# Will this change to a Trainium2 kernel pass its check?

The kernel runs 3 model parts in a row (amd135, samvit, qwen05) on the 8 cores of one Trainium2 chip. It is written with Tile and Bass and kept as a source tree under src/, which a build step joins into one file. The check builds it, runs it in the instruction-level simulator with the race detector on, and compares the outputs with a reference. The source before the change passes.

## The change

~~~diff
--- a/src/amd135/feed.py
+++ b/src/amd135/feed.py
@@ -33,7 +33,7 @@
     nc, s, sb = k.nc, k.s, k.sb
     outproj.mix_operand(k, nc.scalar.copy, nc.scalar.wait_ge, 0)
     outproj.mix_operand(k, nc.scalar.copy, nc.scalar.wait_ge, 1)
-    nc.scalar.wait_ge(s.summed, 2)
+    nc.scalar.wait_ge(s.widened, 2)
     norm.square(k, sb.x[:], sb.hid[:].rearrange("p a f -> p (a f)")[:, 0:768], st)
     nc.scalar.wait_ge(s.scaled, 1)
     for n in range(PIECES):
@@ -43,17 +43,16 @@
     mlp.hid_out(k, PIECES - 1)
 def dve(k, st, gain, last):
     nc, s, sb = k.nc, k.s, k.sb
-    for i in range(2):
-        nc.vector.wait_ge(s.joined, i + 1)
-        outproj.residual(k, i, i, s.summed, sb.xn)
+    outproj.add_residual(k, sb.xn, (0, 1), s.joined, 1, s.summed)
     for i in range(2):
         norm.gain_blocks(k, sb.hT2, gain, i, 2 + i)
+    outproj.add_residual(k, sb.x, (0, 1), s.joined, 1, s.widened)
     nc.vector.wait_ge(s.scaled, 1)
     for n in range(PIECES):
         mlp.gate_times_up(k, n, st[:, 4:5])
-    for i, bank in enumerate(DOWN):
-        nc.vector.wait_ge(s.down_done, 2 * (PIECES - 1) + i + 1)
-        outproj.residual(k, bank, i, s.summed_f, sb.xb, not last)
+    outproj.add_residual(k, sb.xb, DOWN, s.down_done, 2 * PIECES - 1, s.next_in)
+    if not last:
+        outproj.add_residual(k, sb.x, DOWN, s.down_done, 2 * PIECES - 1, s.next_x)
 def run(k, layer, w, loads, last):
     s, sb, bank = k.s, k.sb, k.whole
     st, gain = sb.stats_m, sb.gains[:, GAIN_M[layer] : GAIN_M[layer] + 6]
@@ -61,7 +60,7 @@
         (s.mix_flipped, 2): [sb.mixF[:], sb.mixH[:]],
         (s.mix_ready, 2): [],
         (s.joined, 2): [sb.mixT[:], w["o"][:]],
-        (s.summed, 2): [], (s.cleared, 1): [sb.kq[:]],
+        (s.summed, 2): [], (s.widened, 2): [], (s.cleared, 1): [sb.kq[:]],
         (s.squared, 1): [], (s.scaled, 1): [sb.minus_half[:]], (s.pool_step, 3): [],
         (s.flipped, 2): [sb.xn[:]],
         (s.operand, 2): [sb.gains[:]],
@@ -72,8 +71,10 @@
         (s.hid_flipped, PIECES): [sb.hid[:], sb.tables[:]],
         (s.hid_ready, PIECES): [bank[4], bank[5]],
         (s.down_done, 2 * PIECES): [w[6 + 3 * n][:] for n in range(PIECES)] + [sb.hidT[:]],
-        (s.summed_f, 2): [sb.x[:], sb.xb[:], bank[6], bank[7]],
+        (s.next_in, 2): [sb.x[:], sb.xb[:], bank[6], bank[7]],
     }
+    if not last:
+        done[(s.next_x, 2)] = [sb.x[:], bank[6], bank[7]]
     with k.tc.tile_critical(name=f"amd{layer}_feed", done=done):
         pe(k, w, loads)
         act(k, st)
--- a/src/common/outproj.py
+++ b/src/common/outproj.py
@@ -33,13 +33,10 @@
                 p, at = row
                 last = nc.tensor.matmul(out, lhsT=sb.ones[p : p + 1, :], rhs=sb.rows[p : p + 1, at + c.start : at + c.stop], start=False, stop=True)
             last.then_inc(s.joined, 1)
-def residual(k, bank, i, signal, narrow=None, wide=True):
+def add_residual(k, out, banks, ready, first, signal):
     nc, x = k.nc, k.sb.x
-    c = slice(384 * i, 384 * i + 384)
-    ps = k.banks[bank][:, 0:384]
-    if narrow is not None:
-        last = nc.vector.tensor_tensor(narrow[:, c], ps, x[:, c], OP.add)
-    if wide:
-        last = nc.vector.tensor_tensor(x[:, c], ps, x[:, c], OP.add)
-    last.then_inc(signal, 1)
+    for i, bank in enumerate(banks):
+        c = slice(384 * i, 384 * i + 384)
+        nc.vector.wait_ge(ready, first + i)
+        nc.vector.tensor_tensor(out[:, c], k.banks[bank][:, 0:384], x[:, c], OP.add).then_inc(signal, 1)
 
--- a/src/common/signals.py
+++ b/src/common/signals.py
@@ -3,7 +3,7 @@
     "squared scaled pool_step flipped operand "
     "projected evacuated turn_step turned split heads_out values_out "
     "scored maxed rowed row_copied spread raised mixed inverted normed cleared "
-    "mix_flipped mix_ready joined summed summed_f gate_done up_done bent bent_twice hid_done hid_flipped hid_ready down_done "
+    "mix_flipped mix_ready joined summed widened next_in next_x gate_done up_done bent bent_twice hid_done hid_flipped hid_ready down_done "
     "down_step centered aggregated"
 ).split()
 RING = 16
--- a/src/samvit/feed.py
+++ b/src/samvit/feed.py
@@ -41,10 +41,8 @@
         nc.scalar.activation(sb.hid[:, n % 2, :], k.banks[EXPAND[n % 2][0]], ACT.Gelu_apprx_tanh).then_inc(s.hid_done, 1)
 def dve(k, st, gain, bias):
     nc, s, sb = k.nc, k.s, k.sb
-    for i in range(2):
-        nc.vector.wait_ge(s.joined, i + 1)
-        outproj.residual(k, i, i, s.summed)
-    nc.vector.wait_ge(s.summed, 2)
+    outproj.add_residual(k, sb.x, (0, 1), s.joined, 1, s.widened)
+    nc.vector.wait_ge(s.widened, 2)
     norm.moments(k, sb.x, st)
     norm.center(k, sb.x, sb.xn, st)
     for i in range(2):
@@ -53,9 +51,7 @@
         nc.vector.wait_ge(s.hid_flipped, n + 1)
         ps = k.banks[FLIP[n % 2]][:, 0:256].bitcast(BF)
         nc.vector.tensor_copy(sb.hidT[:, n % 3].rearrange("p b t -> p (b t)"), ps).then_inc(s.hid_ready, 1)
-    for i, bank in enumerate(DOWN):
-        nc.vector.wait_ge(s.down_done, 2 * (PIECES - 1) + i + 1)
-        outproj.residual(k, bank, i, s.summed_f, sb.xb, False)
+    outproj.add_residual(k, sb.xb, DOWN, s.down_done, 2 * PIECES - 1, s.next_in)
 def run(k, w, loads):
     s, sb, bank = k.s, k.sb, k.whole
     st = sb.stats_m
@@ -64,7 +60,7 @@
         (s.mix_flipped, 2): [sb.mixF[:], sb.mixH[:]],
         (s.mix_ready, 2): [],
         (s.joined, 2): [sb.mixT[:], w["o"][:]],
-        (s.summed, 2): [],
+        (s.widened, 2): [],
         (s.aggregated, 2): [], (s.squared, 1): [], (s.scaled, 1): [sb.minus_half[:]], (s.pool_step, 1): [],
         (s.centered, 2): [st[:]],
         (s.flipped, 2): [sb.xn[:]],
@@ -74,7 +70,7 @@
         (s.hid_flipped, PIECES): [sb.hid[:], sb.tables[:]],
         (s.hid_ready, PIECES): [bank[4], bank[5]],
         (s.down_done, 2 * PIECES): [w[5 + 2 * n][:] for n in range(PIECES)] + [sb.hidT[:], sb.rows[:], sb.ones[:]],
-        (s.summed_f, 2): [sb.x[:], sb.xb[:], bank[6], bank[7]],
+        (s.next_in, 2): [sb.x[:], sb.xb[:], bank[6], bank[7]],
     }
     with k.tc.tile_critical(name="sam_feed", done=done):
         stream.refill(k, loads, done)
~~~

## Review

Nothing has been printed yet beyond the diff, which splits the residual addition into separate passes and renames semaphores. What do the pe, act, dve and run functions of the amd135 feed block look like before the change?

~~~text
$ cat -n src/amd135/feed.py | sed -n '1,80p'
1	from src.common import attention, mlp, norm, outproj, stream
2	from src.common.mlp import DOWN, EXPAND
3	from src.amd135.config import EPS, GAIN_M, PIECES, WIDTH
4	def pe(k, w, loads):
5	    s, sb = k.s, k.sb
6	    outproj.flip_full(k)
7	    outproj.join(k, w["o"], (0, 1, 2, 3))
8	    outproj.flip_half(k)
9	    outproj.join(k, w["o"], (4, 5), None)
10	    for i in range(2):
11	        k.nc.tensor.wait_ge(s.summed, i + 1)
12	        norm.flip_blocks(k, sb.xn, i, 2 + i)
13	    def both(n):
14	        for i, signal in enumerate((s.gate_done, s.up_done)):
15	            stream.arrived(k, w, 4 + 3 * n + i, loads)
16	            mlp.expand(k, n, w[4 + 3 * n + i], EXPAND[n % 2][i], signal, n == 0 and i == 0)
17	    def down(n):
18	        stream.arrived(k, w, 6 + 3 * n, loads)
19	        mlp.contract(k, n, w[6 + 3 * n], n == PIECES - 1)
20	    both(0)
21	    both(1)
22	    mlp.flip_hid(k, 0)
23	    both(2)
24	    down(0)
25	    mlp.flip_hid(k, 1)
26	    both(3)
27	    mlp.flip_hid(k, 2)
28	    down(1)
29	    down(2)
30	    mlp.flip_hid(k, 3)
31	    down(3)
32	def act(k, st):
33	    nc, s, sb = k.nc, k.s, k.sb
34	    outproj.mix_operand(k, nc.scalar.copy, nc.scalar.wait_ge, 0)
35	    outproj.mix_operand(k, nc.scalar.copy, nc.scalar.wait_ge, 1)
36	    nc.scalar.wait_ge(s.summed, 2)
37	    norm.square(k, sb.x[:], sb.hid[:].rearrange("p a f -> p (a f)")[:, 0:768], st)
38	    nc.scalar.wait_ge(s.scaled, 1)
39	    for n in range(PIECES):
40	        mlp.bend_gate(k, n, st[:, 3:4])
41	        if n:
42	            mlp.hid_out(k, n - 1)
43	    mlp.hid_out(k, PIECES - 1)
44	def dve(k, st, gain, last):
45	    nc, s, sb = k.nc, k.s, k.sb
46	    for i in range(2):
47	        nc.vector.wait_ge(s.joined, i + 1)
48	        outproj.residual(k, i, i, s.summed, sb.xn)
49	    for i in range(2):
50	        norm.gain_blocks(k, sb.hT2, gain, i, 2 + i)
51	    nc.vector.wait_ge(s.scaled, 1)
52	    for n in range(PIECES):
53	        mlp.gate_times_up(k, n, st[:, 4:5])
54	    for i, bank in enumerate(DOWN):
55	        nc.vector.wait_ge(s.down_done, 2 * (PIECES - 1) + i + 1)
56	        outproj.residual(k, bank, i, s.summed_f, sb.xb, not last)
57	def run(k, layer, w, loads, last):
58	    s, sb, bank = k.s, k.sb, k.whole
59	    st, gain = sb.stats_m, sb.gains[:, GAIN_M[layer] : GAIN_M[layer] + 6]
60	    done = {
61	        (s.mix_flipped, 2): [sb.mixF[:], sb.mixH[:]],
62	        (s.mix_ready, 2): [],
63	        (s.joined, 2): [sb.mixT[:], w["o"][:]],
64	        (s.summed, 2): [], (s.cleared, 1): [sb.kq[:]],
65	        (s.squared, 1): [], (s.scaled, 1): [sb.minus_half[:]], (s.pool_step, 3): [],
66	        (s.flipped, 2): [sb.xn[:]],
67	        (s.operand, 2): [sb.gains[:]],
68	        (s.gate_done, PIECES): [w[4 + 3 * n][:] for n in range(PIECES)],
69	        (s.up_done, PIECES): [w[5 + 3 * n][:] for n in range(PIECES)] + [sb.hT2[:]],
70	        (s.bent, PIECES): [], (s.bent_twice, PIECES): [],
71	        (s.hid_done, PIECES): [sb.gated[:], st[:], bank[0], bank[2]],
72	        (s.hid_flipped, PIECES): [sb.hid[:], sb.tables[:]],
73	        (s.hid_ready, PIECES): [bank[4], bank[5]],
74	        (s.down_done, 2 * PIECES): [w[6 + 3 * n][:] for n in range(PIECES)] + [sb.hidT[:]],
75	        (s.summed_f, 2): [sb.x[:], sb.xb[:], bank[6], bank[7]],
76	    }
77	    with k.tc.tile_critical(name=f"amd{layer}_feed", done=done):
78	        pe(k, w, loads)
79	        act(k, st)
80	        norm.scale(k, st, WIDTH, EPS, True)
~~~

The lines show dve running the gain blocks after the two residual sums and act waiting on summed before the square; the change puts a second read of banks 0 and 1 after the gain blocks. Which banks does mlp.expand write, and which waits stand in front of that write?

~~~text
$ cat -n src/common/mlp.py | sed -n '1,80p'
1	from src.common.kinds import ACT, BF, OP
2	EXPAND, FLIP, DOWN = ((0, 1), (2, 3)), (4, 5), (6, 7)
3	def expand(k, n, w, bank, signal, first_waits, row=None):
4	    nc, sb, s = k.nc, k.sb, k.s
5	    if n >= 2:
6	        nc.tensor.wait_ge(s.hid_done, n - 1)
7	    for b in range(6):
8	        if first_waits and b in (0, 3):
9	            nc.tensor.wait_ge(s.operand, 1 + b // 3)
10	        last = nc.tensor.matmul(k.banks[bank], lhsT=sb.hT2[:, b, :], rhs=w[:, b, :], start=b == 0, stop=b == 5 and row is None)
11	    if row is not None:
12	        p, c = row
13	        last = nc.tensor.matmul(k.banks[bank], lhsT=sb.ones[p : p + 1, :], rhs=sb.rows[p : p + 1, c : c + 512], start=False, stop=True)
14	    last.then_inc(signal, 1)
15	def flip_hid(k, n):
16	    nc, sb, s = k.nc, k.sb, k.s
17	    nc.tensor.wait_ge(s.hid_done, n + 1)
18	    if n >= 2:
19	        nc.tensor.wait_ge(s.hid_ready, n - 1)
20	    ps = k.banks[FLIP[n % 2]][:, 0:256].bitcast(BF)
21	    for b in range(4):
22	        last = nc.tensor.transpose(ps[:, b * 128 : b * 128 + 128], sb.hid[:, n % 2, b * 128 : b * 128 + 128], sb.ident)
23	    last.then_inc(s.hid_flipped, 1)
24	def contract(k, n, w, last_piece, row=None):
25	    nc, sb, s = k.nc, k.sb, k.s
26	    nc.tensor.wait_ge(s.hid_ready, n + 1)
27	    for i, bank in enumerate(DOWN):
28	        c = slice(i * 384, i * 384 + 384)
29	        for b in range(4):
30	            last = nc.tensor.matmul(
31	                k.banks[bank][:, 0:384], lhsT=sb.hidT[:, n % 3, b, :], rhs=w[:, b, c],
32	                start=n == 0 and b == 0, stop=last_piece and b == 3 and row is None,
33	            )
34	        if last_piece and row is not None:
35	            p, at = row
36	            last = nc.tensor.matmul(k.banks[bank][:, 0:384], lhsT=sb.ones[p : p + 1, :], rhs=sb.rows[p : p + 1, at + c.start : at + c.stop], start=False, stop=True)
37	        last.then_inc(s.down_done, 1)
38	def bend_gate(k, n, half_scale):
39	    nc, sb, s = k.nc, k.sb, k.s
40	    nc.scalar.wait_ge(s.gate_done, n + 1)
41	    if n >= 2:
42	        nc.scalar.wait_ge(s.hid_done, n - 1)
43	    nc.scalar.activation(sb.gated[:, n % 2, :], k.banks[EXPAND[n % 2][0]], ACT.Tanh, scale=half_scale).then_inc(s.bent, 1)
44	def hid_out(k, n):
45	    nc, sb, s = k.nc, k.sb, k.s
46	    nc.scalar.wait_ge(s.hid_flipped, n + 1)
47	    ps = k.banks[FLIP[n % 2]][:, 0:256].bitcast(BF)
48	    nc.scalar.copy(sb.hidT[:, n % 3].rearrange("p b t -> p (b t)"), ps).then_inc(s.hid_ready, 1)
49	def gate_times_up(k, n, half_square):
50	    nc, sb, s = k.nc, k.sb, k.s
51	    g, u = (k.banks[b] for b in EXPAND[n % 2])
52	    t = sb.gated[:, n % 2, :]
53	    nc.vector.wait_ge(s.bent, n + 1)
54	    nc.vector.scalar_tensor_tensor(t, t, 1.0, g, OP.add, OP.mult).then_inc(s.bent_twice, 1)
55	    nc.vector.wait_ge(s.bent_twice, n + 1)
56	    nc.vector.wait_ge(s.up_done, n + 1)
57	    if n >= 2:
58	        nc.vector.wait_ge(s.hid_flipped, n - 1)
59	    nc.vector.scalar_tensor_tensor(sb.hid[:, n % 2, :], t, half_square, u, OP.mult, OP.mult).then_inc(s.hid_done, 1)
~~~

Lines 2 to 10 of mlp.py, with feed.py line 16, show the first gate product writing bank EXPAND[0][0], which is 0, after operand reaches 1, so a late bank 0 read on dve is a first hazard. Which engine raises operand in norm.gain_blocks, and what do flip_blocks, square and scale wait on?

~~~text
$ cat -n src/common/norm.py | sed -n '1,80p'
1	from src.common.kinds import ACT, BF, OP
2	def square(k, x, junk, st):
3	    k.nc.scalar.activation(junk, x, ACT.Square, accum_out=st[:, 0:1]).then_inc(k.s.squared, 1)
4	def scale(k, st, width, eps, halves):
5	    nc, s, n = k.nc, k.s, st.shape[0]
6	    nc.gpsimd.wait_ge(s.squared, 1)
7	    nc.gpsimd.tensor_scalar(st[:, 1:2], st[:, 0:1], 1.0 / width, eps, OP.mult, OP.add).then_inc(s.pool_step, 1)
8	    nc.gpsimd.wait_ge(s.pool_step, 1)
9	    last = nc.gpsimd.tensor_tensor(st[:, 2:3], st[:, 1:2], k.sb.minus_half[0:n], OP.pow)
10	    if halves:
11	        last.then_inc(s.pool_step, 1)
12	        nc.gpsimd.wait_ge(s.pool_step, 2)
13	        nc.gpsimd.tensor_scalar(st[:, 3:4], st[:, 2:3], 0.5, None, OP.mult).then_inc(s.pool_step, 1)
14	        nc.gpsimd.wait_ge(s.pool_step, 3)
15	        last = nc.gpsimd.tensor_tensor(st[:, 4:5], st[:, 3:4], st[:, 2:3], OP.mult)
16	    last.then_inc(s.scaled, 1)
17	def flip_blocks(k, x, i, bank):
18	    ps = k.banks[bank].bitcast(BF)
19	    for b in range(3):
20	        c = (3 * i + b) * 128
21	        last = k.nc.tensor.transpose(ps[:, b * 128 : b * 128 + 128], x[:, c : c + 128], k.sb.ident)
22	    last.then_inc(k.s.flipped, 1)
23	def gain_blocks(k, hT, gain, i, bank):
24	    nc, s = k.nc, k.s
25	    nc.vector.wait_ge(s.flipped, i + 1)
26	    ps = k.banks[bank][:, 0:192].bitcast(BF).rearrange("p (b t) -> p b t", b=3)
27	    g = gain[:, 3 * i : 3 * i + 3].unsqueeze(2).to_broadcast([128, 3, 128])
28	    nc.vector.tensor_tensor(hT[:, 3 * i : 3 * i + 3, :], ps, g, OP.mult).then_inc(s.operand, 1)
29	def moments(k, x, st):
30	    nc, s = k.nc, k.s
31	    for i in range(2):
32	        nc.vector.bn_stats(st[:, 6 * i : 6 * i + 6], x[:, 384 * i : 384 * i + 384]).then_inc(s.aggregated, 1)
33	    nc.vector.wait_ge(s.aggregated, 2)
34	    nc.vector.bn_aggr(st[:, 12:14], st[:, 0:12]).then_inc(s.squared, 1)
35	def deviation_scale(k, st, eps):
36	    nc, s = k.nc, k.s
37	    nc.gpsimd.wait_ge(s.squared, 1)
38	    nc.gpsimd.tensor_scalar(st[:, 14:15], st[:, 13:14], eps, None, OP.add).then_inc(s.pool_step, 1)
39	    nc.gpsimd.wait_ge(s.pool_step, 1)
40	    nc.gpsimd.tensor_tensor(st[:, 15:16], st[:, 14:15], k.sb.minus_half[:], OP.pow).then_inc(s.scaled, 1)
41	def center(k, x, xn, st):
42	    nc, s = k.nc, k.s
43	    nc.vector.wait_ge(s.scaled, 1)
44	    for i in range(2):
45	        c = slice(384 * i, 384 * i + 384)
46	        nc.vector.tensor_scalar(xn[:, c], x[:, c], st[:, 12:13], st[:, 15:16], OP.subtract, OP.mult).then_inc(s.centered, 1)
47	def gain_bias_blocks(k, hT, gain, bias, i, bank):
48	    nc, s = k.nc, k.s
49	    nc.vector.wait_ge(s.flipped, i + 1)
50	    ps = k.banks[bank][:, 0:192].bitcast(BF)
51	    for b in range(3):
52	        n = 3 * i + b
53	        last = nc.vector.tensor_scalar(hT[:, n, :], ps[:, b * 128 : b * 128 + 128], gain[:, n : n + 1], bias[:, n : n + 1], OP.mult, OP.add)
54	    last.then_inc(s.operand, 1)
~~~

In norm.py lines 23 to 28 the vector engine raises operand; no wait on widened appears ahead of expand. The hazards are the bank 0 and 1 reads against expand, x against square, and the done bookkeeping of next_in and next_x. The source of expand shows operand as its wait for the first piece; stream.arrived stands ahead of it on the tensor engine in feed.py line 15. Does stream.arrived make the tensor engine wait on anything that the vector engine raises after the late additions to x?

~~~text
$ cat -n src/common/stream.py | sed -n '1,80p'
1	from src.common.arena import ring_piece
2	UNITS = (0, 3, 6, 9) + tuple(range(12, 36, 2))
3	class Piece:
4	    def __init__(self, k, name, place, shape, loads, unit=None):
5	        self.tensor = ring_piece(k.nc, k.arena, name, UNITS[place] if unit is None else unit, shape)
6	        self.place = place
7	        self.loads = [(cut(self.tensor), src) for cut, src in loads]
8	    def __getitem__(self, index):
9	        return self.tensor[index]
10	def rows_of(src):
11	    return src.rearrange("(b p) n -> p b n", p=128)
12	def whole(t):
13	    return t[:]
14	def head_rows(src):
15	    heads = src.rearrange("(j t e) n -> e j t n", j=4, t=3)
16	    return [
17	        (lambda t: t[0:64, 0:4, :], heads[:, :, 0, :]), (lambda t: t[64:128, 0:4, :], heads[:, :, 2, :]),
18	        (lambda t: t[0:64, 4:6, :], heads[:, 0:4:2, 1, :]), (lambda t: t[64:128, 4:6, :], heads[:, 1:4:2, 1, :]),
19	    ]
20	def start(k, name, loads):
21	    done = {}
22	    with k.tc.tile_critical(name=name, done=done):
23	        refill(k, loads, done)
24	def arrived(k, w, place, loads):
25	    if any(piece is w[place] for piece, _, _ in loads):
26	        k.nc.tensor.wait_ge(k.s.ring[w[place].place], 16 * len(w[place].loads))
27	def refill(k, loads, done):
28	    for piece, signal, count in loads:
29	        if signal is not None:
30	            k.nc.sync.wait_ge(signal, count)
31	        sem = k.s.ring[piece.place]
32	        for out, src in piece.loads:
33	            k.nc.sync.dma_start(out=out, in_=src).then_inc(sem, 16)
34	        done[(sem, 16 * len(piece.loads))] = [piece[:]]
~~~

Lines 24 to 34 of stream.py show arrived waiting on a ring semaphore whose load may wait for a signal. Expand indexes k.banks[0] and k.banks[1], but no line printed so far says where these banks lie. Which lines in src/ define banks and whole?

~~~text
$ grep -rnE 'banks *=|whole *=|banks=|whole=|psum|PSUM' src
src/schedule.py:58:    k = SimpleNamespace(tc=tc, nc=nc, ins=ins, outs=outs, arena=arena, sb=arena.sb, banks=arena.banks, whole=arena.whole, s=open_signals(tc))
src/common/arena.py:75:    twos = [nc.alloc_psum_tensor(f"banks{i}{i + 1}", [128, 1024], F32) for i in (0, 2)]
src/common/arena.py:76:    ones = [nc.alloc_psum_tensor(f"bank{i}", [128, 512], F32) for i in range(4, 8)]
src/common/arena.py:77:    banks = [t[:, c : c + 512] for t in twos for c in (0, 512)] + [t[:] for t in ones]
src/common/arena.py:78:    whole = [t[:] for t in twos for _ in range(2)] + [t[:] for t in ones]
src/common/arena.py:79:    return SimpleNamespace(base=base, total=total, start=start, sb=put, banks=banks, whole=whole)
~~~

Schedule line 58 binds banks to arena.banks, which arena.py lines 75 to 78 cut out of PSUM tensors. In which order do the sections run, and which loads belong to the two amd135 feeds?

~~~text
$ cat -n src/schedule.py | sed -n '52,110p'
52	    if between:
53	        between()
54	    feed()
55	def run(tc, ins, outs):
56	    nc = tc.nc
57	    arena = open_arena(nc)
58	    k = SimpleNamespace(tc=tc, nc=nc, ins=ins, outs=outs, arena=arena, sb=arena.sb, banks=arena.banks, whole=arena.whole, s=open_signals(tc))
59	    a0, a1, w = amd_loads.pieces(k, 0), amd_loads.pieces(k, 1), sam_loads.pieces(k)
60	    s = k.s
61	    def now(w, *places):
62	        return [(w[p], None, 0) for p in places]
63	    def heard(w, *places):
64	        first, *rest = places
65	        return [(w[first], s.scored, 1)] + now(w, *rest)
66	    def joined(w, *places):
67	        first, *rest = places
68	        return [(w[first], s.joined, 2)] + now(w, *rest)
69	    with tc.manual_schedule(engines=IN_ORDER):
70	        k.pid = nc.gpsimd.partition_id()
71	        k.odd = k.pid % 2
72	        prologue(k)
73	        stream.start(k, "stream", now(a0, *"kqvo"))
74	        transformer(
75	            k, lambda: amd_heads.run(k, 0, a0, []),
76	            lambda: amd_attend.run(k, 0, heard(a0, *range(4, 12))),
77	            lambda: amd_feed.run(k, 0, a0, joined(a0, 12, 13, 14, 15) + now(a1, *"kqvo"), False),
78	            beside=lambda cc: later_tables(k), between=lambda: consts.gains_to_columns(k, k.sb.gains_late, 38, 24, 5),
79	        )
80	        transformer(
81	            k, lambda: amd_heads.run(k, 1, a1, []),
82	            lambda: amd_attend.run(k, 1, heard(a1, *range(4, 12))),
83	            lambda: amd_feed.run(k, 1, a1, joined(a1, 12, 13, 14, 15) + now(w, *"kqvo"), True),
84	        )
85	        transformer(
86	            k, lambda: sam_heads.run(k, w, []),
87	            lambda: sam_attend.run(k, heard(w, 4, 5, 6, 7, 8, 9)),
88	            lambda: sam_feed.run(k, w, joined(w, *range(10, 16))),
89	            shared=[k.sb.gather], beside=lambda cc: exchange.gather_rows(k, cc, exchange.SLOTS, k.sb.xb[:]), between=lambda: store(k, outs[0]),
90	        )
91	    q = open_plan(k)
92	    qwen_load.weights(k, q)
93	    qwen.cache_transposes(k, q)
94	    qwen.share_input(k, q)
95	    with exchange.open_exchange(k, [k.sb.gather], 1) as cc:
96	        exchange.gather_rows(k, cc, 0, k.sb.xb[:])
97	    store(k, outs[1])
98	    qwen.qkv(k, q)
99	    qwen.own_tokens(k, q)
100	    qwen.attention(k, q)
101	    qwen.out_project(k, q)
102	    qwen.share_h(k, q)
103	    qwen.feed_forward(k, q)
104	    qwen.collect(k, q)
~~~

Schedule lines 73 to 77 load a0 pieces 4 to 11 during the attend section, so arrived places no wait ahead of the first expand. The critical section in feed.py takes a done dictionary of semaphores and tiles. Semaphores of the changed feed include next_in and next_x, and x is listed under both. Which pages of docs/ describe the rules of done?

~~~text
$ grep -rnE 'done=|done\b.*semaphore' docs
(library or docs, not printed)
~~~

The grep pointed to docs/trainium-docs/programming-models/02-tile.md lines 118 to 160. What does that range require of keys, counts, coverage and tiles under several keys?

~~~text
$ cat -n docs/trainium-docs/programming-models/02-tile.md | sed -n '116,166p'
(library or docs, not printed)
~~~

02-tile.md lines 118 to 164 say that Tile adds no waits between the instructions of a body and that a tile under several keys counts as finished when all are reached, so next_in with next_x is allowed. Whether a bank 0 read without a semaphore edge to the tensor engine's write is reported depends on the detector's rule. Among the docs lines printed so far, none states how the simulator compares two accesses to one PSUM bank. Which lines of lib/concourse define the race detector or its messages?

~~~text
$ grep -rnE 'race_detect|RaceDetect|detect_race|vector.clock race|[Dd]ata race' lib/concourse
(library or docs, not printed)
~~~

The race grep pointed to lib/concourse/race_detector.pyi. Does it compare accesses by clocks or by timing?

~~~text
$ cat -n lib/concourse/race_detector.pyi | sed -n '105,184p'
(library or docs, not printed)
~~~

The detector stub at lines 183 to 184 keeps engine clocks, so a missing semaphore edge likely counts. In samvit/feed.py, which engine steps sit between the widened sums and the first expand?

~~~text
$ cat -n src/samvit/feed.py | sed -n '1,60p'
1	from src.common import mlp, norm, outproj, stream
2	from src.common.kinds import ACT, BF
3	from src.common.mlp import DOWN, EXPAND, FLIP
4	from src.samvit.config import BIAS_M, EPS, GAIN_M, PIECES, ROW_UP, ROWS
5	def pe(k, w, loads):
6	    s, sb = k.s, k.sb
7	    outproj.flip_full(k)
8	    outproj.join(k, w["o"], (0, 1, 2, 3))
9	    outproj.flip_half(k)
10	    outproj.join(k, w["o"], (4, 5), ROWS["o"])
11	    for i in range(2):
12	        k.nc.tensor.wait_ge(s.centered, i + 1)
13	        norm.flip_blocks(k, sb.xn, i, 2 + i)
14	    def up(n):
15	        stream.arrived(k, w, 4 + 2 * n, loads)
16	        mlp.expand(k, n, w[4 + 2 * n], EXPAND[n % 2][0], s.up_done, n == 0, ROW_UP[n])
17	    def down(n):
18	        stream.arrived(k, w, 5 + 2 * n, loads)
19	        mlp.contract(k, n, w[5 + 2 * n], n == PIECES - 1, ROWS["down"])
20	    up(0)
21	    up(1)
22	    for n in range(3):
23	        mlp.flip_hid(k, n)
24	        up(n + 2)
25	        down(n)
26	    mlp.flip_hid(k, 3)
27	    up(5)
28	    mlp.flip_hid(k, 4)
29	    down(3)
30	    down(4)
31	    mlp.flip_hid(k, 5)
32	    down(5)
33	def act(k):
34	    nc, s, sb = k.nc, k.s, k.sb
35	    outproj.mix_operand(k, nc.scalar.copy, nc.scalar.wait_ge, 0)
36	    outproj.mix_operand(k, nc.scalar.copy, nc.scalar.wait_ge, 1)
37	    for n in range(PIECES):
38	        nc.scalar.wait_ge(s.up_done, n + 1)
39	        if n >= 2:
40	            nc.scalar.wait_ge(s.hid_flipped, n - 1)
41	        nc.scalar.activation(sb.hid[:, n % 2, :], k.banks[EXPAND[n % 2][0]], ACT.Gelu_apprx_tanh).then_inc(s.hid_done, 1)
42	def dve(k, st, gain, bias):
43	    nc, s, sb = k.nc, k.s, k.sb
44	    for i in range(2):
45	        nc.vector.wait_ge(s.joined, i + 1)
46	        outproj.residual(k, i, i, s.summed)
47	    nc.vector.wait_ge(s.summed, 2)
48	    norm.moments(k, sb.x, st)
49	    norm.center(k, sb.x, sb.xn, st)
50	    for i in range(2):
51	        norm.gain_bias_blocks(k, sb.hT2, gain, bias, i, 2 + i)
52	    for n in range(PIECES):
53	        nc.vector.wait_ge(s.hid_flipped, n + 1)
54	        ps = k.banks[FLIP[n % 2]][:, 0:256].bitcast(BF)
55	        nc.vector.tensor_copy(sb.hidT[:, n % 3].rearrange("p b t -> p (b t)"), ps).then_inc(s.hid_ready, 1)
56	    for i, bank in enumerate(DOWN):
57	        nc.vector.wait_ge(s.down_done, 2 * (PIECES - 1) + i + 1)
58	        outproj.residual(k, bank, i, s.summed_f, sb.xb, False)
59	def run(k, w, loads):
60	    s, sb, bank = k.s, k.sb, k.whole
~~~

In 02-tile.md the kernel's own duties begin at line 166, where the earlier range ended. Does that list treat two accesses inside a body on different engines, or on one engine, as ordered without a semaphore?

~~~text
$ cat -n docs/trainium-docs/programming-models/02-tile.md | sed -n '166,190p'
(library or docs, not printed)
~~~

02-tile.md lines 166 to 173 leave the order of a body's instructions against each other to the kernel's waits and drains, and samvit/feed.py keeps its wide sums ahead of moments. What remains decisive is the amd135 read of banks 0 and 1 behind the gain blocks, with operand as the wait inside expand for the first gate product; does the run report it?

## Verdict

1. In amd135 the change writes xn first (summed), runs both gain_blocks, and then adds banks 0 and 1 into x (widened). Before, both sums preceded gain_blocks on the vector engine.
2. Before: norm.py line 28 raised operand after the bank reads, so the operand wait in mlp.py lines 8 to 10 also protected banks 0 and 1.
3. Now: expand for gate 0 writes bank 0 at operand 1 and 2, and up 0 then writes bank 1. The x sums follow the operand increments. The pe lines wait on summed, not on widened; arrived adds no wait for a0 pieces 4 and 5, loaded in attend (schedule.py lines 76 and 77, stream.py lines 24 to 26). 02-tile.md says Tile adds no waits between the instructions of a body. The write and the read are unordered: this likely fires.
4. Square of x: act waits for widened 2, then squared and scaled order the later vector reads. Closed.
5. Samvit: the x sums stand before moments, center and operand. Closed.
6. next_in and next_x: x and banks 6 and 7 are under both keys, and a tile under several keys needs all of them. The counts are two each, and first is 2 * PIECES - 1 as in the old wait. Closed.
7. The detector keeps engine clocks, so it likely reports a data race on bank 0 or 1.

Forecast: data race.

## The check

~~~text
tile_stack_amd135_samvit_qwen05.py: 27 modules, 1358 lines
E   concourse.bass_interp.WorkerRaceCondition: Worker process crashed during simulation: 1 (exit code 1), 2 (exit code 1), 3 (exit code 1), 4 (exit code 1), 5 (exit code 1), 6 (exit code 1), 7 (exit code 1), 8 (exit code 1)
E   Worker 1 raised bass_rust.PsumBankConflict: PSUM bank conflict (core 0): DVE READ(banks01) and the earlier PE WRITE(banks01) both use PSUM bank 0, partitions 0-31, and nothing orders them: the earlier instruction is PE instruction #244 and engine DVE is only synchronized with PE instructions through #240. Two engines may not access one 2048-byte PSUM bank within the same 32-partition quadrant at the same time, reads included and whether or not their bytes overlap (here partitions 0-127 on PE and 0-127 on DVE): the bank is one single-ported RAM per partition and the hardware does not arbitrate. On trn2 the NEFF runs to completion and NRT reports TRAINIUM_NC_ERROR_TYPE_PSUM_COLLISION (NRT_EXEC_COMPLETED_WITH_ERR, code 1004), a colliding read can return corrupted data and a colliding Activation or DVE write is mostly dropped; measured for every pairing of a PE write, an Activation read or write and a DVE read or write in one block, clean across quadrants and across banks. Order the two with a semaphore wait, or put them on different banks. (neuron-cc's scheduler fences such pairs, i
E   Prior Instruction I-790 :  PE Matmult wait:S[operand]>=4 out=[dt.float32@banks01_set:[[1024, 128], [1, 512]]] in=[dt.bfloat16@timed_kernel/amd0_gate0_145_set+1536:[[3072, 128], [1, 512]], dt.bfloat16@timed_kernel/hT2_113_set+384:[[768, 128], [1, 128]]] start_tensor_calc=False stop_tensor_calc=False tile_size=(128, 128) tile_position=(0, 0)  layer=timed_kernel
E   Current Instruction I-945 : DVE TensorTensor wait:S[joined]>=1 out=[dt.float32@timed_kernel/x_94_set:[[768, 128], [1, 384]]] in=[dt.float32@banks01_set:[[1024, 128], [1, 384]], dt.float32@timed_kernel/x_94_set:[[768, 128], [1, 384]]] op=AluOpType.add  update:S[widened]++1 layer=timed_kernel
E   Prior WRITE AP: PhysicalAccessPattern(ap=[[1024, 128], [1, 512]], offset=0, dtype=dt.float32, dynamic_ap_info=None, memref='banks01', memsetref='banks01_set', shape_register=None, bass_ap=None)
E   Current READ AP: PhysicalAccessPattern(ap=[[1024, 128], [1, 384]], offset=0, dtype=dt.float32, dynamic_ap_info=None, memref='banks01', memsetref='banks01_set', shape_register=None, bass_ap=None)
E   Prior Instruction Traceback:
E     File "test_sim_stack_amd135_samvit_qwen05.py", line 1161, in test_tile_stack_amd135_samvit_qwen05
E       _rtest()
E     File "test_sim_stack_amd135_samvit_qwen05.py", line 867, in test_tile_stack_amd135_samvit_qwen05
E       _ret = tile_stack_amd135_samvit_qwen05_kernel(tc, ins, outs)
E     File "src/main.py:16, in tile_stack_amd135_samvit_qwen05_kernel
E       schedule__run(tc, ins, outs)
E     File "src/schedule.py:74, in schedule__run
E       schedule__transformer(
E     File "src/schedule.py:54, in schedule__transformer
E       feed()
E     File "src/schedule.py:77, in <lambda>
E       lambda: amd135_feed__run(k, 0, a0, joined(a0, 12, 13, 14, 15) + now(a1, *"kqvo"), False),
E     File "src/amd135/feed.py:79, in amd135_feed__run
E       amd135_feed__pe(k, w, loads)
E     File "src/amd135/feed.py:20, in amd135_feed__pe
E       both(0)
E     File "src/amd135/feed.py:16, in both
E       common_mlp__expand(k, n, w[4 + 3 * n + i], common_mlp__EXPAND[n % 2][i], signal, n == 0 and i == 0)
E     File "src/common/mlp.py:10, in common_mlp__expand
E       last = nc.tensor.matmul(k.banks[bank], lhsT=sb.hT2[:, b, :], rhs=w[:, b, :], start=b == 0, stop=b == 5 and row is None)
E   Current Instruction Traceback:
E     File "test_sim_stack_amd135_samvit_qwen05.py", line 1161, in test_tile_stack_amd135_samvit_qwen05
E       _rtest()
E     File "test_sim_stack_amd135_samvit_qwen05.py", line 867, in test_tile_stack_amd135_samvit_qwen05
E       _ret = tile_stack_amd135_samvit_qwen05_kernel(tc, ins, outs)
E     File "src/main.py:16, in tile_stack_amd135_samvit_qwen05_kernel
E       schedule__run(tc, ins, outs)
E     File "src/schedule.py:74, in schedule__run
E       schedule__transformer(
E     File "src/schedule.py:54, in schedule__transformer
E       feed()
E     File "src/schedule.py:77, in <lambda>
E       lambda: amd135_feed__run(k, 0, a0, joined(a0, 12, 13, 14, 15) + now(a1, *"kqvo"), False),
...
E       common_outproj__add_residual(k, sb.x, (0, 1), s.joined, 1, s.widened)
E     File "src/common/outproj.py:41, in common_outproj__add_residual
E       nc.vector.tensor_tensor(out[:, c], k.banks[bank][:, 0:384], x[:, c], common_kinds__OP.add).then_inc(signal, 1)
E   (The other workers' errors are in this exception's `raised`, and on stderr.)
1 failed
~~~

## Finding the cause

The run reports a PSUM bank conflict: the vector engine's widened sum reads bank 0 with no order against a gate 0 matmul that waits on operand. How do the vector engine's lines and the tensor engine's waits stand in the changed src/amd135/feed.py, so that the sums can be placed exactly?

~~~text
$ cat -n src/amd135/feed.py | sed -n '1,80p'
1	from src.common import attention, mlp, norm, outproj, stream
2	from src.common.mlp import DOWN, EXPAND
3	from src.amd135.config import EPS, GAIN_M, PIECES, WIDTH
4	def pe(k, w, loads):
5	    s, sb = k.s, k.sb
6	    outproj.flip_full(k)
7	    outproj.join(k, w["o"], (0, 1, 2, 3))
8	    outproj.flip_half(k)
9	    outproj.join(k, w["o"], (4, 5), None)
10	    for i in range(2):
11	        k.nc.tensor.wait_ge(s.summed, i + 1)
12	        norm.flip_blocks(k, sb.xn, i, 2 + i)
13	    def both(n):
14	        for i, signal in enumerate((s.gate_done, s.up_done)):
15	            stream.arrived(k, w, 4 + 3 * n + i, loads)
16	            mlp.expand(k, n, w[4 + 3 * n + i], EXPAND[n % 2][i], signal, n == 0 and i == 0)
17	    def down(n):
18	        stream.arrived(k, w, 6 + 3 * n, loads)
19	        mlp.contract(k, n, w[6 + 3 * n], n == PIECES - 1)
20	    both(0)
21	    both(1)
22	    mlp.flip_hid(k, 0)
23	    both(2)
24	    down(0)
25	    mlp.flip_hid(k, 1)
26	    both(3)
27	    mlp.flip_hid(k, 2)
28	    down(1)
29	    down(2)
30	    mlp.flip_hid(k, 3)
31	    down(3)
32	def act(k, st):
33	    nc, s, sb = k.nc, k.s, k.sb
34	    outproj.mix_operand(k, nc.scalar.copy, nc.scalar.wait_ge, 0)
35	    outproj.mix_operand(k, nc.scalar.copy, nc.scalar.wait_ge, 1)
36	    nc.scalar.wait_ge(s.widened, 2)
37	    norm.square(k, sb.x[:], sb.hid[:].rearrange("p a f -> p (a f)")[:, 0:768], st)
38	    nc.scalar.wait_ge(s.scaled, 1)
39	    for n in range(PIECES):
40	        mlp.bend_gate(k, n, st[:, 3:4])
41	        if n:
42	            mlp.hid_out(k, n - 1)
43	    mlp.hid_out(k, PIECES - 1)
44	def dve(k, st, gain, last):
45	    nc, s, sb = k.nc, k.s, k.sb
46	    outproj.add_residual(k, sb.xn, (0, 1), s.joined, 1, s.summed)
47	    for i in range(2):
48	        norm.gain_blocks(k, sb.hT2, gain, i, 2 + i)
49	    outproj.add_residual(k, sb.x, (0, 1), s.joined, 1, s.widened)
50	    nc.vector.wait_ge(s.scaled, 1)
51	    for n in range(PIECES):
52	        mlp.gate_times_up(k, n, st[:, 4:5])
53	    outproj.add_residual(k, sb.xb, DOWN, s.down_done, 2 * PIECES - 1, s.next_in)
54	    if not last:
55	        outproj.add_residual(k, sb.x, DOWN, s.down_done, 2 * PIECES - 1, s.next_x)
56	def run(k, layer, w, loads, last):
57	    s, sb, bank = k.s, k.sb, k.whole
58	    st, gain = sb.stats_m, sb.gains[:, GAIN_M[layer] : GAIN_M[layer] + 6]
59	    done = {
60	        (s.mix_flipped, 2): [sb.mixF[:], sb.mixH[:]],
61	        (s.mix_ready, 2): [],
62	        (s.joined, 2): [sb.mixT[:], w["o"][:]],
63	        (s.summed, 2): [], (s.widened, 2): [], (s.cleared, 1): [sb.kq[:]],
64	        (s.squared, 1): [], (s.scaled, 1): [sb.minus_half[:]], (s.pool_step, 3): [],
65	        (s.flipped, 2): [sb.xn[:]],
66	        (s.operand, 2): [sb.gains[:]],
67	        (s.gate_done, PIECES): [w[4 + 3 * n][:] for n in range(PIECES)],
68	        (s.up_done, PIECES): [w[5 + 3 * n][:] for n in range(PIECES)] + [sb.hT2[:]],
69	        (s.bent, PIECES): [], (s.bent_twice, PIECES): [],
70	        (s.hid_done, PIECES): [sb.gated[:], st[:], bank[0], bank[2]],
71	        (s.hid_flipped, PIECES): [sb.hid[:], sb.tables[:]],
72	        (s.hid_ready, PIECES): [bank[4], bank[5]],
73	        (s.down_done, 2 * PIECES): [w[6 + 3 * n][:] for n in range(PIECES)] + [sb.hidT[:]],
74	        (s.next_in, 2): [sb.x[:], sb.xb[:], bank[6], bank[7]],
75	    }
76	    if not last:
77	        done[(s.next_x, 2)] = [sb.x[:], bank[6], bank[7]]
78	    with k.tc.tile_critical(name=f"amd{layer}_feed", done=done):
79	        pe(k, w, loads)
80	        act(k, st)
~~~

Lines 46 to 49 of the changed feed.py put the sums into x behind the gain blocks, and lines 10 to 20 show the tensor engine waiting on summed and then entering both(0), without a wait on widened. Does placing the sums into x between summed and the gain blocks order the bank 0 and 1 reads?

The message names a PSUM bank conflict on bank 0 of core 0: the vector engine reads banks01 for the sum into x that raises widened, while an earlier gate 0 matmul of the tensor engine, waiting on operand, writes that bank, and nothing orders the two. Line 49 of the changed src/amd135/feed.py sets it off, since add_residual for sb.x now stands behind the gain_blocks loop of lines 47 and 48. norm.py line 28 raises operand there, so operand no longer says that the vector engine has finished with banks 0 and 1. mlp.py lines 8 to 10 let expand write bank 0 on operand alone, and feed.py lines 4 to 20 hold no wait on widened. Before the change both sums preceded the gain blocks, and operand covered the reads.

~~~diff
--- a/src/amd135/feed.py
+++ b/src/amd135/feed.py
@@ -44,9 +44,9 @@
 def dve(k, st, gain, last):
     nc, s, sb = k.nc, k.s, k.sb
     outproj.add_residual(k, sb.xn, (0, 1), s.joined, 1, s.summed)
+    outproj.add_residual(k, sb.x, (0, 1), s.joined, 1, s.widened)
     for i in range(2):
         norm.gain_blocks(k, sb.hT2, gain, i, 2 + i)
-    outproj.add_residual(k, sb.x, (0, 1), s.joined, 1, s.widened)
     nc.vector.wait_ge(s.scaled, 1)
     for n in range(PIECES):
         mlp.gate_times_up(k, n, st[:, 4:5])
~~~

The check likely passes. Both halves of xn still come first, so the flips can start before the sums into x, and operand again follows the reads of banks 0 and 1 on the vector engine. The values of x, xn and xb stay the same; a further hazard in next_x is unlikely.

~~~text
tile_stack_amd135_samvit_qwen05.py: 27 modules, 1358 lines
Relative error of output 0 in the simulator: 6.249e-03
Relative error of output 1 in the simulator: 7.863e-03
Relative error of output 2 in the simulator: 8.676e-03
1 passed
~~~

The fix was run again with one part left out at a time (lines of the changed kernel):
- src/amd135/feed.py:47: needed; without it: E   concourse.bass_interp.DeadlockException: Deadlock detected!
- src/amd135/feed.py:49: needed; without it: E   AssertionError: tile_critical(done=...) (traced at src/amd135/feed.py:79): the body adds 4 to Sem127 (widened), but done= lists 2

## Why

In src/amd135/feed.py the change put the sums into x, which read banks 0 and 1 and raise widened, behind the gain_blocks loop. That loop raises operand (norm.py line 28), and expand in mlp.py writes bank 0 for gate 0 after waiting on operand; pe has no wait on widened. The run reported PsumBankConflict on core 0: a vector-engine read of bank 0 raising widened, against an earlier tensor-engine matmul waiting on operand, with nothing ordering the two. Moving the sums into x between the xn sums and gain_blocks was the whole patch, and the check passed. The runs do not isolate bank 1.

In these runs, the amd135 feed failed with the x sums' reads of banks 0 and 1 behind the operand increments, and held with them ahead.

Read before the verdict: src/amd135/feed.py:1-80, src/common/mlp.py:1-80, src/common/norm.py:1-80, src/common/stream.py:1-80, src/schedule.py:52-110, docs/trainium-docs/programming-models/02-tile.md:116-166, lib/concourse/race_detector.pyi:105-184, src/samvit/feed.py:1-60, docs/trainium-docs/programming-models/02-tile.md:166-190.
